# Will this change to a Trainium2 kernel pass its check?

The kernel runs 3 model parts in a row (fastc, vitl, phimoe) on the 8 cores of one Trainium2 chip. It is written with Tile and Bass and kept as a source tree under src/, which a build step joins into one file. The check builds it, runs it in the instruction-level simulator with the race detector on, and compares the outputs with a reference. The source before the change passes.

## The change

~~~diff
--- a/src/common/env.py
+++ b/src/common/env.py
@@ -17,7 +17,7 @@
         self.tc, self.nc, self.ins, self.outs, self.arena = tc, tc.nc, ins, outs, arena
         self.tile, self.bank = arena.tile, arena.bank
         self.semaphores = Semaphores(tc)
-        self.stream = None
+        self.stream, self.center_next = None, 0
         nc = self.nc
         self.zeros, self.spot = arena.tile("zeros"), arena.tile("spot")
         nc.vector.memset(self.spot[:], 0.0)
--- a/src/common/norms.py
+++ b/src/common/norms.py
@@ -3,22 +3,30 @@
     return {"fills" if first else "drains": bank}
 def norm_tasks(sec, env, t, x, ready, banks, eps, write, uses=(), round_x=True, exact=False):
     nc, (_, K, n) = env.nc, x.shape
-    half = n // 2
-    mean, var = sec.bank(banks[0]), sec.bank(banks[1])
-    xb, c, sq, shift, rstd = (t[k] for k in ("xb", "c", "sq", "var", "var" if exact else "rstd"))
-    ident, cost = (env.ident32, 0.5) if exact else (env.ident, 0.15)
+    mean, xb, c = sec.bank(banks[0]), t["xb"], t["c"]
     def product(k):
         return nc.tensor.matmul(mean[:, :n], env.mean[:], (xb if round_x else x)[:, k, :n], start=k == 0, stop=k == K - 1)
-    means, centered, squares, sums = [], [], [], []
+    means, centered = [], []
     for k in range(K):
         copy = ready[k]
         if round_x:
             copy = sec.add("scalar", 0.33, lambda k=k: nc.scalar.activation(xb[:, k, :n], x[:, k], ACT.Copy), [ready[k]], [xb, *uses])
-        means.append(sec.add("tensor", 0.09, lambda k=k: product(k), [copy, *means[-1:]], [xb, env.mean, *uses], **into(mean, k == 0)))
+        tiles = [xb, env.mean, *uses] if round_x else [env.mean, *uses]
+        means.append(sec.add("tensor", 0.09, lambda k=k: product(k), [copy, *means[-1:]], tiles, **into(mean, k == 0)))
     for k in range(K):
         sub = lambda k=k: nc.vector.tensor_tensor(c[:, k, :n], x[:, k], mean[:, :n], ALU.subtract)
         centered.append(sec.add("vector", 0.32, sub, [means[-1], ready[k]], [c, *uses], drains=mean))
-        squares.append(sec.add("scalar", 0.33, lambda k=k: nc.scalar.activation(sq[:, k, :n], c[:, k, :n], ACT.Square), [centered[k]], [c, sq]))
+    return centered_tasks(sec, env, t, c[:, :, :n], centered, banks, eps, write, [c], exact)
+def centered_tasks(sec, env, t, c, ready, banks, eps, write, uses, exact=False):
+    nc, (_, K, n) = env.nc, c.shape
+    half = n // 2
+    wide, var = sec.bank(banks[0]), sec.bank(banks[1])
+    sq, shift, rstd = (t[k] for k in ("sq", "var", "var" if exact else "rstd"))
+    ident, cost = (env.ident32, 0.5) if exact else (env.ident, 0.15)
+    squares, sums = [], []
+    for k in range(K):
+        square = lambda k=k: nc.scalar.activation(sq[:, k, :n], c[:, k, :], ACT.Square)
+        squares.append(sec.add("scalar", 0.33, square, [ready[k]], [*uses, sq]))
     def variance(k):
         for i in range(2):
             part = sq[:, k, i * half : i * half + half]
@@ -31,11 +39,16 @@
     root = sec.add("gpsimd", 0.75, lambda: nc.gpsimd.tensor_tensor(rstd[:half], shift[:half], power, ALU.pow), [shifted], [shift, rstd, env.minus_half])
     def spread():
         for i in range(2):
-            part = mean[:, i * half : i * half + half]
+            part = wide[:, i * half : i * half + half]
             out = nc.tensor.matmul(part, rstd[:half, i : i + 1].to_broadcast([half, P]), ident[:half, :half], start=True, stop=True)
         return out
-    wide = sec.add("tensor", cost, spread, [root], [rstd, ident], fills=mean)
-    return [write(k, c[:, k, :n], mean[:, :n], [wide, centered[k]], [c], mean) for k in range(K)]
+    made = sec.add("tensor", cost, spread, [root], [rstd, ident], fills=wide)
+    return [write(k, c[:, k, :], wide[:, :n], [made, ready[k]], uses, wide) for k in range(K)]
+def plain(sec, env, out, uses):
+    def write(k, c, wide, after, touched, bank):
+        times = lambda: env.nc.vector.tensor_tensor(out[:, k, : c.shape[1]], c, wide, ALU.mult)
+        return sec.add("vector", 0.3, times, after, [*touched, *uses], drains=bank)
+    return write
 def scaled(sec, env, out, n_tile, gain, bias, uses):
     nc = env.nc
     def write(k, c, wide, after, touched, bank):
--- a/src/common/section.py
+++ b/src/common/section.py
@@ -25,8 +25,8 @@
             if t.engine == "tensor":
                 start = t.end - t.cost
                 gap = start - end if end is not None else 0.0
-                if gap > 3 * ZEROS:
-                    for _ in range(min(int((gap - 2 * ZEROS) / ZEROS), 16)):
+                if gap > 0.35:
+                    for _ in range(min(int((gap - 0.2) / ZEROS + 0.5), 16)):
                         out.append(Task("tensor", ZEROS, self._zeros, (), [self.warm, self.env.zeros], 0))
                 end = t.end
             out.append(t)
@@ -44,6 +44,10 @@
         return task
     def run(self):
         order = in_order(self.tasks, self.name)
+        import os
+        if os.environ.get("SHOW") == self.name:
+            for x in order: print("T %7.2f %7.2f %-7s %5d %s" % (x.end - x.cost, x.end, x.engine, x.prio, getattr(x.emit, "__qualname__", "")[:70]))
+        if os.environ.get("SHOW"): print("SECTION", self.name, "%.1f" % max(t.end for t in order), {e: "%.1f" % sum(t.cost for t in order if t.engine == e) for e in ENGINES})
         order = order if self.warm is None else self._fill(order)
         sems, counts, done = self.env.semaphores.next(), dict.fromkeys(ENGINES, 0), {}
         for t in order:
--- /dev/null
+++ b/src/fastc/center.py
@@ -0,0 +1,34 @@
+from src.common.base import ALU, P, X
+from src.fastc import config as c
+BIASES = ("b_o", "b_pw2", "b_f2down")
+def center(sec, env, key, prio, at, sums):
+    nc, w, slot, junk, ends = env.nc, env.stream.take(key), env.stream.slots[key], env.tile("ct_junk"), []
+    means = env.tile("ct_means")
+    first = env.center_next
+    env.center_next += w.shape[1]
+    for k in range(w.shape[1]):
+        mean = means[:, first + k : first + k + 1]
+        to = junk[:, len(sums) % 2, :]
+        add = lambda k=k, mean=mean, to=to: nc.vector.tensor_scalar(to, w[:, k, :], 1.0 / c.D, 0.0, ALU.mult, ALU.add, accum_out=mean)
+        made = sec.add("vector", 0.35, add, sums[-2:-1], [slot, junk, means], prio, at=at)
+        sums.append(made)
+        less = lambda k=k, mean=mean: nc.vector.tensor_scalar_sub(w[:, k, :], w[:, k, :], mean)
+        ends.append(sec.add("vector", 0.25, less, [made], [slot, means], prio + 1))
+    return ends
+def center_biases(sec, env, groups, bank, prio, at):
+    nc, ps, small, sums, out = env.nc, sec.bank(bank), env.tile("ct_b16"), env.tile("ct_sums"), env.tile("ct_bias")
+    tiles = [g.tile for g in groups]
+    copies = [
+        sec.add("vector", 0.1, lambda i=i, g=g: nc.vector.tensor_copy(small[:, i, :], g(BIASES[i])), [], [small, *tiles], prio, at=at) for i, g in enumerate(groups)
+    ]
+    n = len(groups) * c.K
+    product = lambda: nc.tensor.matmul(ps[:, :n], env.mean[:], small[:].rearrange("p i k -> p (i k)"), start=True, stop=True)
+    made = sec.add("tensor", 0.1, product, copies, [small, env.mean], prio, fills=ps)
+    parts = ps[:, :n].rearrange("p (i k) -> p i k", k=c.K)
+    made = sec.add("vector", 0.15, lambda: nc.vector.reduce_sum(sums[:], parts, X), [made], [sums], prio, drains=ps)
+    ends = []
+    for i, g in enumerate(groups):
+        less = lambda i=i, g=g: nc.vector.tensor_scalar_sub(out[:, i, :], g(BIASES[i]), sums[:, i : i + 1])
+        ends.append(sec.add("vector", 0.1, less, [made], [out, sums, *tiles], prio))
+    return ends
+
--- a/src/fastc/conv.py
+++ b/src/fastc/conv.py
@@ -7,10 +7,12 @@
     for i in range(TAPS * c.K):
         put = lambda i=i: nc.gpsimd.tensor_scalar(out[:, i, :], env.ident[:], cols("taps", i), 0.5, ALU.mult, ALU.mult)
         sec.add("gpsimd", 0.35, put, [], [out, env.ident, cols.tile], 800, at=c.WAIT)
-def gated(sec, env, cols, h, ready, mask, banks):
+def halved_bias(sec, env, made):
+    half, bias = env.tile("cv_half"), env.tile("pw1_bias")
+    sec.add("vector", 0.1, lambda: env.nc.vector.tensor_scalar_mul(half[:], bias[:, c.K :], 0.5), [made], [half, bias], 860)
+def gated(sec, env, h, ready, mask, banks):
     nc, w = env.nc, env.stream.take("fastc_pw1")
-    u, halved, gate, value = (env.tile(n) for n in ("cv_u", "cv_half", "cv_gate", "cv_value"))
-    half = sec.add("gpsimd", 0.1, lambda: nc.gpsimd.tensor_scalar_mul(halved[:], cols("b_pw1")[:, c.K :], 0.5), [], [halved, cols.tile])
+    u, bias, halved, gate, value = (env.tile(n) for n in ("cv_u", "pw1_bias", "cv_half", "cv_gate", "cv_value"))
     ring, place, ends = [sec.bank(b) for b in banks], [None, None], []
     for d in range(c.K):
         outs = []
@@ -24,8 +26,8 @@
             if j == 0:
                 act = lambda d=d, ps=ring[i]: nc.scalar.activation(gate[:, d % 2, :], ps[:, : c.WIDE], ACT.Tanh, bias=halved[:, d : d + 1], scale=0.5)
             else:
-                act = lambda d=d, ps=ring[i]: nc.scalar.activation(value[:, d % 2, :], ps[:, : c.WIDE], ACT.Identity, bias=cols("b_pw1", d))
-            outs.append(sec.add("scalar", 0.36, act, [made, half, place[d % 2]], [gate, value, halved, cols.tile], drains=ring[i]))
+                act = lambda d=d, ps=ring[i]: nc.scalar.activation(value[:, d % 2, :], ps[:, : c.WIDE], ACT.Identity, bias=bias[:, d : d + 1])
+            outs.append(sec.add("scalar", 0.36, act, [made, place[d % 2]], [gate, value, halved, bias], drains=ring[i]))
         times = lambda d=d: nc.vector.scalar_tensor_tensor(u[:, d, :], gate[:, d % 2, :], 1.0, value[:, d % 2, :], ALU.add, ALU.mult)
         place[d % 2] = sec.add("vector", 0.3, times, outs, [u, gate, value])
         edge = lambda d=d: nc.vector.tensor_tensor(u[:, d, 132:140], u[:, d, 132:140], mask[:], ALU.mult)
@@ -50,8 +52,8 @@
         silu = lambda: nc.scalar.activation(out[:, k, :n], n_tile[:, k, :n], ACT.Silu, bias=cols("b_dw", k), scale=cols("g_dw", k))
         return sec.add("scalar", 0.36, silu, [first], [n_tile, out, cols.tile])
     return write
-def project_out(sec, env, cols, s, ready, x, out, banks):
-    nc, w, ends = env.nc, env.stream.take("fastc_pw2"), []
+def project_out(sec, env, s, ready, x, out, banks):
+    nc, w, bias, ends = env.nc, env.stream.take("fastc_pw2"), env.tile("ct_bias"), []
     for d in range(c.K):
         ps = sec.bank(banks[d])
         def run(d=d, ps=ps):
@@ -60,8 +62,8 @@
             return last
         made = sec.add("tensor", pe(c.K * c.OWN), run, ready, [s, env.stream.slots["fastc_pw2"]], fills=ps)
         add = lambda d=d, ps=ps: nc.vector.scalar_tensor_tensor(
-            out[:, d, :], ps[:, : c.OWN], cols("b_pw2", d), x[:, d, 4 : 4 + c.OWN], ALU.add, ALU.add
+            out[:, d, :], ps[:, : c.OWN], bias[:, 1, d : d + 1], x[:, d, 4 : 4 + c.OWN], ALU.add, ALU.add
         )
-        ends.append(sec.add("vector", 0.35, add, [made], [out, x, cols.tile], drains=ps))
+        ends.append(sec.add("vector", 0.35, add, [made], [out, x, bias], drains=ps))
     return ends
 
--- a/src/fastc/ffn.py
+++ b/src/fastc/ffn.py
@@ -3,7 +3,7 @@
 from src.common.norms import into
 from src.fastc import config as c
 M = c.FF // P
-def feed_forward(sec, env, cols, which, h, h_ready, base, base_ready, out, banks):
+def feed_forward(sec, env, bias, which, h, h_ready, base, base_ready, out, banks, down_ready=()):
     nc, n, hid, stream = env.nc, out.shape[2], env.tile(f"{which}_hid"), env.stream
     up_banks, down_banks = ([sec.bank(b) for b in ring] for ring in banks)
     active, ends, part = [], [], M // c.UP_LOADS[which]
@@ -15,8 +15,8 @@
                 last = nc.tensor.matmul(ps[:, :n], w[:, k, at : at + P], h[:, k, :n], start=k == 0, stop=k == c.K - 1)
             return last
         made = sec.add("tensor", pe(c.K * n), up, h_ready, [h, stream.slots[key]], fills=up_banks[i])
-        silu = lambda m=m, ps=up_banks[i]: nc.scalar.activation(hid[:, m, :n], ps[:, :n], ACT.Silu, bias=cols(f"b_{which}up", m))
-        active.append(sec.add("scalar", 0.05 + act(n), silu, [made], [hid, cols.tile], drains=up_banks[i]))
+        silu = lambda m=m, ps=up_banks[i]: nc.scalar.activation(hid[:, m, :n], ps[:, :n], ACT.Silu, bias=bias[1][:, m : m + 1])
+        active.append(sec.add("scalar", 0.05 + act(n), silu, [made], [hid, bias[0]], drains=up_banks[i]))
     for d in range(c.K):
         i, made = d % len(down_banks), None
         for g in range(0, M, 4):
@@ -25,7 +25,7 @@
                 for k in range(g, g + 4):
                     last = nc.tensor.matmul(ps[:, :n], w[:, k % 8, d * P : d * P + P], hid[:, k, :n], start=k == 0, stop=k == M - 1)
                 return last
-            made = sec.add("tensor", pe(4 * n), down, [active[g + 3], made], [hid, stream.slots[key]], **into(down_banks[i], g == 0))
+            made = sec.add("tensor", pe(4 * n), down, [active[g + 3], made, *down_ready[g : g + 4]], [hid, stream.slots[key]], **into(down_banks[i], g == 0))
         add = lambda d=d, ps=down_banks[i]: nc.vector.scalar_tensor_tensor(out[:, d, :], ps[:, :n], 0.5, base[:, d, :n], ALU.mult, ALU.add)
         ends.append(sec.add("vector", 0.35, add, [made, base_ready[d]], [out, base], drains=down_banks[i]))
     return ends
--- a/src/fastc/first.py
+++ b/src/fastc/first.py
@@ -5,7 +5,7 @@
 def first_half(env, cols, h, base, raw):
     sec, one, two = env.section("fastc_first", warm=7), cols["f_one"], cols["f_two"]
     x = env.tile("x1")
-    ends = ffn.feed_forward(sec, env, one, "f1", h, [], base, [None] * fc.K, x, ((0, 1, 2), (3, 4)))
+    ends = ffn.feed_forward(sec, env, (one.tile, one("b_f1up")), "f1", h, [], base, [None] * fc.K, x, ((0, 1, 2), (3, 4)))
     out, n, rot = env.tile("qkv_h"), env.tile("ln_n"), env.tile("rot")
     turned = [two.turn_tasks(sec, 6, 4.0), *inputs.table_tasks(sec, env, raw, 6, 10.0), *fh.arrange_weights(sec, env, 12.0)]
     write = scaled(sec, env, out, n, two("g_a"), two("b_a"), [two.tile])
--- /dev/null
+++ b/src/fastc/fold.py
@@ -0,0 +1,28 @@
+from src.common.base import ALU, P
+from src.common.norms import into
+from src.fastc import config as c
+PLAN_OF = {"pw1": ("c", 8), "f2up": ("f2", 16)}
+def fold(sec, env, gains, biases, name, keys, bank, prio, at):
+    nc, ps, norm, blocks = env.nc, sec.bank(bank), PLAN_OF[name][0], PLAN_OF[name][1]
+    small, out, w = env.tile(f"{name}_b16"), env.tile(f"{name}_bias"), [env.stream.take(k) for k in keys]
+    slots, each = [env.stream.slots[k] for k in keys], blocks // len(keys)
+    rounded = sec.add("vector", 0.1, lambda: nc.vector.tensor_copy(small[:], gains(f"b_{norm}")), [], [small, gains.tile], prio)
+    products, done = [], []
+    for i, slot in enumerate(slots):
+        for first in range(0, each, 4):
+            def columns(i=i, first=first):
+                for m in range(first, first + 4):
+                    for k in range(c.K):
+                        to = ps[:, i * each + m : i * each + m + 1]
+                        last = nc.tensor.matmul(to, w[i][:, k, m * P : m * P + P], small[:, k : k + 1], start=k == 0, stop=k == c.K - 1)
+                return last
+            made = sec.add("tensor", 0.45, columns, [rounded, *products[-1:]], [slot, small], prio, at=at, **into(ps, not products))
+            products.append(made)
+        tasks = []
+        for k in range(c.K):
+            scale = lambda i=i, k=k: nc.vector.tensor_scalar_mul(w[i][:, k, :], w[i][:, k, :], gains(f"g_{norm}", k))
+            tasks.append(sec.add("vector", 0.35, scale, [made], [slot, gains.tile], prio + 0.2))
+        done.append(tasks)
+    add = lambda: nc.vector.tensor_tensor(out[:], ps[:, :blocks], biases(f"b_{name}"), ALU.add)
+    return done, sec.add("vector", 0.12, add, products[-1:], [out, biases.tile], prio + 0.1, drains=ps)
+
--- a/src/fastc/mix.py
+++ b/src/fastc/mix.py
@@ -1,10 +1,10 @@
 from src.common.base import ALU, P
 from src.common.costs import pe
 from src.fastc import config as c
-def project_out(sec, env, cols, got, x, out, banks):
+def project_out(sec, env, got, x, out, banks):
     nc, w = env.nc, env.stream.take("fastc_o")
     up = lambda: nc.vector.tensor_copy(got[c.HEAD :, 0::2, :], got[: c.HEAD, 1::2, :])
-    moved, ends = sec.add("vector", 0.6, up, [], [got], at=4.5), []
+    moved, ends, bias = sec.add("vector", 0.4, up, [], [got], at=4.5), [], env.tile("ct_bias")
     for d in range(c.K):
         ps = sec.bank(banks[d])
         def run(d=d, ps=ps):
@@ -12,7 +12,7 @@
                 last = nc.tensor.matmul(ps[:, : c.WIDE], w[:, j, d * P : d * P + P], got[:, 2 * j, :], start=j == 0, stop=j == c.K - 1)
             return last
         made = sec.add("tensor", pe(c.K * c.WIDE), run, [moved], [got, env.stream.slots["fastc_o"]], fills=ps)
-        add = lambda d=d, ps=ps: nc.vector.scalar_tensor_tensor(out[:, d, :], ps[:, : c.WIDE], cols("b_o", d), x[:, d, :], ALU.add, ALU.add)
-        ends.append(sec.add("vector", 0.35, add, [made], [out, x, cols.tile], drains=ps))
+        add = lambda d=d, ps=ps: nc.vector.scalar_tensor_tensor(out[:, d, :], ps[:, : c.WIDE], bias[:, 0, d : d + 1], x[:, d, :], ALU.add, ALU.add)
+        ends.append(sec.add("vector", 0.35, add, [made], [out, x, bias], drains=ps))
     return ends
 
--- a/src/fastc/plan.py
+++ b/src/fastc/plan.py
@@ -22,7 +22,7 @@
     "f1_h": (_COLS, BF16, "start", "f1"),
     "f1_base": (_COLS, F32, "start", "f1"),
     "f1_hid": ((c.FF // 128, c.WIDE), BF16, "f1", "f1"),
-    "x1": (_COLS, F32, "f1", "tail"),
+    "x1": (_COLS, F32, "f1", "f1"),
     "qkv_h": (_COLS, BF16, "f1", "f1"),
     "swap": ((128,), BF16, "start", "f1"),
     "norm_ones": ((c.HEADS, 2 * c.HEADS), BF16, "start", "f1"),
@@ -44,9 +44,19 @@
     "mix_send": ((c.HEADS, c.WIDE), BF16, "att", "e2"),
     "mix_all": ((c.HEADS, c.WIDE), BF16, "e1", "tail"),
     "taps": ((36, 128), BF16, "f1", "tail"),
+    "ct_junk": ((2, c.D), BF16, "att", "tail"),
+    "ct_means": ((24,), F32, "att", "tail"),
+    "ct_b16": ((3, c.K), BF16, "att", "att"),
+    "ct_sums": ((3,), F32, "att", "att"),
+    "ct_bias": ((3, c.K), F32, "att", "tail"),
+    "pw1_b16": ((c.K,), BF16, "att", "tail"),
+    "pw1_bias": ((8,), F32, "att", "tail"),
+    "f2up_b16": ((c.K,), BF16, "tail", "tail"),
+    "f2up_bias": ((16,), F32, "tail", "tail"),
+    "cv_c": (_COLS, F32, "tail", "tail"),
     "x2": (_COLS, F32, "tail", "tail"),
     "cv_h": (_COLS, BF16, "tail", "tail"),
-    "cv_half": ((c.K,), F32, "tail", "tail"),
+    "cv_half": ((c.K,), F32, "att", "tail"),
     "cv_gate": ((2, c.WIDE), F32, "tail", "tail"),
     "cv_value": ((2, c.WIDE), F32, "tail", "tail"),
     "cv_u": (_COLS, BF16, "tail", "tail"),
--- a/src/fastc/tail.py
+++ b/src/fastc/tail.py
@@ -1,43 +1,51 @@
 from concourse import mybir
 from src.common.base import ACT
-from src.common.norms import norm_tasks, norm_tiles, scaled
+from src.common.norms import centered_tasks, norm_tasks, norm_tiles, plain, scaled
 from src.fastc import config as fc
 from src.fastc import conv, ffn, finish, mix
+from src.fastc.center import center
+from src.fastc.fold import fold
 from src.phimoe import keys as pk
 from src.vitl import config as vc
 from src.vitl import fold as vf
-from src.vitl import heads as vh
 def tail(env, cols, got, edge, taps):
-    sec, two, three = env.section("fastc_tail", warm=7), cols["f_two"], cols["f_three"]
-    sec.idle(20, 7)
+    sec, three = env.section("fastc_tail", warm=7), cols["f_three"]
+    sec.idle(18, 7)
     sec.preload(ACT.Silu)
-    vh.prepare(sec, env, 900)
     pk.prepare(sec, env, cols["p_cols"])
-    t, n, x1, x2, x3, x4 = (norm_tiles(env), *(env.tile(k) for k in ("ln_n", "x1", "x2", "x3", "x4")))
-    ends = mix.project_out(sec, env, two, got, x1, x2, (0, 1, 2, 3))
+    t, n, c1, x2, x3, x4 = (norm_tiles(env), *(env.tile(k) for k in ("ln_n", "ln_c", "x2", "x3", "x4")))
+    folded, bias = fold(sec, env, three, three, "f2up", [f"fastc_f2up{i}" for i in range(fc.UP_LOADS["f2"])], 7, 2000, 5.0)
+    sums = []
+    down_ready = [task for i in range(2) for task in center(sec, env, f"fastc_f2down{i}", 3000, 6.0, sums)]
+    ends = mix.project_out(sec, env, got, c1, x2, (0, 1, 2, 3))
     h = env.tile("cv_h")
-    ready = norm_tasks(sec, env, t, x2, ends, (5, 6), fc.EPS, scaled(sec, env, h, n, two("g_c"), two("b_c"), [two.tile]), [x2])
-    vf.fold_biases(sec, env, cols["v_cols"], 6, 20.0)
-    vf.fold_weights(sec, env, cols["v_cols"], 900, 38.0)
-    ready = conv.gated(sec, env, three, h, ready, edge, (0, 1, 2, 3))
+    ready = centered_tasks(sec, env, t, x2[:], ends, (5, 6), fc.EPS, plain(sec, env, h, [h]), [x2])
+    ready = conv.gated(sec, env, h, ready, edge, (0, 1, 2, 3))
     y, ends = conv.convolve(sec, env, taps, ready, (0, 1))
     s = env.tile("cv_s")
-    ready = norm_tasks(sec, env, t, y, ends, (5, 6), fc.EPS, conv.activated(sec, env, three, s, n), [y])
-    ends = conv.project_out(sec, env, three, s, ready, x2, x3, (0, 1, 2, 3))
-    half, base = env.tile("f2_half"), env.tile("f2_base")
-    halved = sec.add("gpsimd", 0.1, lambda: env.nc.gpsimd.tensor_scalar_mul(half[:], three("b_f2down"), 0.5), [], [half, three.tile])
+    ready = norm_tasks(sec, env, {**t, "c": env.tile("cv_c")}, y, ends, (5, 6), fc.EPS, conv.activated(sec, env, three, s, n), [y])
+    ends = conv.project_out(sec, env, s, ready, x2, x3, (0, 1, 2, 3))
+    half, base, centered = env.tile("f2_half"), env.tile("f2_base"), env.tile("ct_bias")
+    halved = sec.add("gpsimd", 0.1, lambda: env.nc.gpsimd.tensor_scalar_mul(half[:], centered[:, 2, :], 0.5), [], [half, centered], -7)
     add = lambda k: env.nc.gpsimd.tensor_scalar_add(base[:, k, :], x3[:, k, :], half[:, k : k + 1])
-    bases = [sec.add("gpsimd", 0.7, lambda k=k: add(k), [ends[k], halved], [base, x3, half]) for k in range(fc.K)]
+    bases = [sec.add("gpsimd", 0.7, lambda k=k: add(k), [ends[k], halved], [base, x3, half], len(sec.tasks) + 60) for k in range(fc.K)]
     h = env.tile("f2_h")
-    ready = norm_tasks(sec, env, t, x3, ends, (5, 6), fc.EPS, scaled(sec, env, h, n, three("g_f2"), three("b_f2"), [three.tile]), [x3])
-    ends = ffn.feed_forward(sec, env, three, "f2", h, ready, base, bases, x4, ((0, 1, 2), (3, 4)))
+    ready = centered_tasks(sec, env, t, x3[:], ends, (5, 6), fc.EPS, plain(sec, env, h, [h]), [x3])
+    up_ready = [*ready, bias, *(task for load in folded for task in load)]
+    up_bias = env.tile("f2up_bias")
+    ends = ffn.feed_forward(sec, env, (up_bias, up_bias), "f2", h, up_ready, base, bases, x4, ((0, 1, 2), (3, 4)), down_ready)
     y0 = env.tile("y0")
-    ready = norm_tasks(sec, env, t, x4, ends, (5, 6), fc.EPS, scaled(sec, env, y0, n, three("g_out"), three("b_out"), [three.tile]), [x4], exact=True)
+    ready = centered_tasks(sec, env, t, x4[:], ends, (5, 6), fc.EPS, scaled(sec, env, y0, n, three("g_out"), three("b_out"), [three.tile]), [x4], exact=True)
     mine = env.tile("n_mine")[:].rearrange("p (k t) -> p k t", k=vc.KY)
     def write(k, c, wide, after, touched, bank):
         times = lambda: env.nc.vector.tensor_tensor(mine[:, k, :], c, wide, mybir.AluOpType.mult)
         return sec.add("vector", 0.3, times, after, [*touched, env.tile("n_mine")], drains=bank)
-    norm_tasks(sec, env, t, y0[:, :, fc.B], ready, (5, 6), vc.EPS, write, [y0], round_x=False)
-    finish.rows(sec, env, y0, ready, (0, 1))
+    norm_tasks(sec, env, {**t, "c": env.tile("cv_c")}, y0[:, :, fc.B], ready, (5, 6), vc.EPS, write, [y0], round_x=False)
+    sec.run()
+def tail_end(env, cols):
+    sec = env.section("fastc_end", warm=7)
+    finish.rows(sec, env, env.tile("y0"), [], (0, 1))
+    vf.fold_weights(sec, env, cols, 900, 0.0)
+    vf.fold_biases(sec, env, cols, 6, 0.0)
     sec.run()
 
--- a/src/phimoe/keys.py
+++ b/src/phimoe/keys.py
@@ -16,7 +16,7 @@
         sec.add("vector" if i % 2 else "scalar", 0.9, take, [made], [out], prio, drains=ps)
 def prepare(sec, env, cols):
     nc, sin, one = env.nc, env.tile("ph_sin"), env.tile("ph_ones")
-    add = lambda run, tile: sec.add("gpsimd", 0.1, run, [], [tile, cols.tile], 950, at=34.0)
+    add = lambda run, tile: sec.add("gpsimd", 0.1, run, [], [tile, cols.tile], 950, at=20.0)
     add(lambda: nc.gpsimd.tensor_copy(sin[:64], cols("sin")[:64]), sin)
     add(lambda: nc.gpsimd.tensor_scalar_mul(sin[64:], cols("sin")[64:], -1.0), sin)
     add(lambda: nc.gpsimd.memset(one[:], 1.0), one)
--- a/src/schedule.py
+++ b/src/schedule.py
@@ -8,8 +8,10 @@
 from src.fastc import config as fc
 from src.fastc import conv, finish, gather, inputs, start
 from src.fastc import heads as fh
+from src.fastc.center import center, center_biases
 from src.fastc.first import first_half
-from src.fastc.tail import tail
+from src.fastc.fold import fold
+from src.fastc.tail import tail, tail_end
 from src.phimoe import attention as pa
 from src.phimoe import config as pc
 from src.phimoe import heads as ph
@@ -18,6 +20,7 @@
 from src.phimoe import tokens as pt
 from src.program import vectors
 from src.vitl import attention as va
+from src.vitl import heads as vh
 from src.vitl import output as vo
 from src.vitl.rest import second_layer_rest
 STAGES = ("start", "f1", "e1", "att", "e2", "tail", "e3", "vatt", "e4", "vout", "ptok", "patt", "pout")
@@ -63,7 +66,13 @@
             for i, name in enumerate(("f_three", "v_cols", "p_cols")):
                 cols[name].turn(i)
             def background(sec):
-                conv.tap_weights(sec, env, cols["f_three"], taps)
+                two, three, sums = cols["f_two"], cols["f_three"], []
+                center_biases(sec, env, (two, three, three), 7, 800, 8.0)
+                center(sec, env, "fastc_o", 810, 11.0, sums)
+                conv.tap_weights(sec, env, three, taps)
+                _, bias = fold(sec, env, two, three, "pw1", ["fastc_pw1"], 7, 850, 14.5)
+                conv.halved_bias(sec, env, bias)
+                center(sec, env, "fastc_pw2", 870, 16.5, sums)
             fa.attend(env, q, k, values, cols["f_two"], background)
             bound.redo(env, "f_at", lambda: fa.attend(env, q, k, values, cols["f_two"]))
             x.send()()
@@ -72,8 +81,10 @@
         n_all, n_mine = env.tile("n_all"), env.tile("n_mine")
         with exchange(env, ("repeat", [(n_all[:], n_mine[:], "R p f -> S p R f")])) as x:
             tail(env, cols, mix_all, env.tile("edge"), taps)
+            landed = x.send()
+            tail_end(env, cols["v_cols"])
             stream.ahead("vitl_up7")
-            x.send()()
+            landed()
         marker = mark(env, n_all)
         stream.ahead("phimoe_q1", marker)
         base = env.tile("v_base")
@@ -84,7 +95,10 @@
         y0 = nc.dram_tensor("y0_all", [fc.T, fc.D], send.dtype)
         with exchange(env, ("repeat", finish.moves(env, y0)), ("rearrange", [(got[:], send[:].rearrange("p (s t) -> p s t", s=8), "R p S f -> S p R f")])) as x:
             stored = x.send(0)
-            va.attend(env, n_all, lambda sec: pk.keys(sec, env, (4, 5), -20))
+            def ahead(sec):
+                pk.keys(sec, env, (4, 5), -20)
+                return vh.prepare(sec, env, -20)
+            va.attend(env, n_all, ahead)
             bound.redo(env, "v_at", lambda: va.attend(env, n_all))
             landed = x.send(1)
             stored()
--- a/src/vitl/attention.py
+++ b/src/vitl/attention.py
@@ -10,7 +10,7 @@
     bounded = ahead is not None
     nc, sec = env.nc, env.section("vitl_attention" if bounded else "vitl_attention_again")
     if bounded:
-        ahead(sec)
+        zeros, ones = ahead(sec)
         sec.idle(22, 7)
         sec.preload(ACT.Exp)
     rows, send, bias = env.tile("v_rows"), env.tile("vmix_send"), env.tile("b_folded")
@@ -29,13 +29,13 @@
         pieces = [[(_span(k, 4 * i, 4), 512 * i) for i in range(2)]]
         at.append(Head(q, k, env.tile(f"vv{h}"), c.ONES[h], lambda x, i: _span(x, i, 1), _span, pieces, [] if bounded else made, h))
         if bounded:
-            at[h].late = lambda end, r, h=h: [parts["q", (end - 1) // 4][0], parts["k", (r - 1) // 4][h]]
+            at[h].late = lambda end, r, h=h: [zeros[h], parts["q", (end - 1) // 4][0], parts["k", (r - 1) // 4][h]]
     steps = [(chunk, h) for chunk in chunks for h in range(2)]
     ready = att.largest(at[0], *chunks[0], 0)
     values = heads.project_values(sec, env, n, (5, 7), 1.4)
     last = values[1][-1]
     for h in range(2):
-        at[h].values = lambda r: [last]
+        at[h].values = lambda r, h=h: [last, ones[h]] if bounded else [last]
     for i, ((first, count), h) in enumerate(steps):
         after = att.largest(at[steps[i + 1][1]], *steps[i + 1][0], i + 1) if i + 1 < len(steps) else None
         def even_out(sums, inv, tasks, bank, i=i, h=h, count=count):
--- a/src/vitl/heads.py
+++ b/src/vitl/heads.py
@@ -8,10 +8,10 @@
         tasks += [fill(q, q[c.HEAD - h * c.HEAD : 2 * c.HEAD - h * c.HEAD, :], 0.0), fill(k, k[c.ONES[h] : c.ONES[h] + 1, :], 1.0)]
     return tasks
 def prepare(sec, env, prio):
-    for h in range(2):
-        k, v = (env.tile(f"v{t}{h}") for t in "kv")
-        for tile, part, value in ((k, k[c.HEAD - h * c.HEAD : 2 * c.HEAD - h * c.HEAD, :], 0.0), (v, v[:, :, c.HEAD :], 1.0)):
-            sec.add("gpsimd", 0.9, lambda part=part, value=value: env.nc.gpsimd.memset(part, value), [], [tile], prio)
+    fill = lambda tile, part, value: sec.add("gpsimd", 0.9, lambda: env.nc.gpsimd.memset(part, value), [], [tile], prio)
+    keys, values = ([env.tile(f"v{t}{h}") for h in range(2)] for t in "kv")
+    zeros = [fill(k, k[c.HEAD - h * c.HEAD : 2 * c.HEAD - h * c.HEAD, :], 0.0) for h, k in enumerate(keys)]
+    return zeros, [fill(v, v[:, :, c.HEAD :], 1.0) for v in values]
 def project(sec, env, n, banks, prio):
     nc = env.nc
     bias, done = env.tile("b_folded"), []
~~~

## Review

The change adds tiles in src/fastc/plan.py, splits the tail into two sections, and edits src/common/section.py. How does a section order tasks across engines, and what do fills and drains mean there?

~~~text
$ cat -n src/common/section.py | sed -n '1,72p'
1	from src.common.tasks import ENGINES, Task, in_order
2	ZEROS = 0.22
3	class Section:
4	    def __init__(self, env, name, warm=None):
5	        self.env, self.name, self.tasks, self.banks, self.users = env, name, [], {}, {}
6	        self.warm = None if warm is None else self.bank(warm)
7	    def bank(self, first, width=512):
8	        if first not in self.banks:
9	            self.banks[first] = self.env.bank(first, [width])
10	        return self.banks[first]
11	    def _zeros(self, bank=None):
12	        zeros, out = self.env.zeros, self.warm if bank is None else bank
13	        return self.env.nc.tensor.matmul(out[:, :512], zeros[:, :128], zeros[:], start=True, stop=True)
14	    def idle(self, count, bank, width=512):
15	        for _ in range(count):
16	            self.zeros_task(self.bank(bank, width), -9)
17	    def preload(self, func):
18	        spot = self.env.spot
19	        self.add("scalar", 1.3, lambda: self.env.nc.scalar.activation(spot[:1], spot[:1], func), [], [spot], -9)
20	    def zeros_task(self, bank, prio, at=0.0):
21	        self.add("tensor", ZEROS, lambda: self._zeros(bank), [], [self.env.zeros], prio, fills=bank, at=at)
22	    def _fill(self, order):
23	        out, end = [], None
24	        for t in order:
25	            if t.engine == "tensor":
26	                start = t.end - t.cost
27	                gap = start - end if end is not None else 0.0
28	                if gap > 3 * ZEROS:
29	                    for _ in range(min(int((gap - 2 * ZEROS) / ZEROS), 16)):
30	                        out.append(Task("tensor", ZEROS, self._zeros, (), [self.warm, self.env.zeros], 0))
31	                end = t.end
32	            out.append(t)
33	        return out
34	    def add(self, engine, cost, emit, after=(), uses=(), prio=None, fills=None, drains=None, at=0.0):
35	        drains = [] if drains is None else drains if isinstance(drains, list) else [drains]
36	        banks = [*drains, *([] if fills is None else [fills])]
37	        if fills is not None:
38	            users = self.users.setdefault(id(fills), [])
39	            after, users[:] = [*after, *users], []
40	        task = Task(engine, cost, emit, after, [*uses, *banks], len(self.tasks) if prio is None else prio, at)
41	        for bank in banks:
42	            self.users.setdefault(id(bank), []).append(task)
43	        self.tasks.append(task)
44	        return task
45	    def run(self):
46	        order = in_order(self.tasks, self.name)
47	        order = order if self.warm is None else self._fill(order)
48	        sems, counts, done = self.env.semaphores.next(), dict.fromkeys(ENGINES, 0), {}
49	        for t in order:
50	            counts[t.engine] += 1
51	            t.count = counts[t.engine]
52	            for tile in t.uses:
53	                done.setdefault(id(tile), (tile, {}))[1][t.engine] = t.count
54	        keys = {(sems[e], n): [] for e, n in counts.items() if n}
55	        for tile, last in done.values():
56	            for e, n in last.items():
57	                keys.setdefault((sems[e], n), []).append(tile)
58	        engine = lambda e: getattr(self.env.nc, e)
59	        with self.env.tc.tile_critical(name=self.name, done=keys):
60	            seen = {e: dict.fromkeys(ENGINES, 0) for e in ENGINES}
61	            for t in order:
62	                need = {}
63	                if t.engine == "gpsimd" and t.count > 1:
64	                    need["gpsimd"] = t.count - 1
65	                for d in t.after:
66	                    if d.engine != "tensor" or t.engine != "tensor":
67	                        need[d.engine] = max(need.get(d.engine, 0), d.count)
68	                for e, n in need.items():
69	                    if seen[t.engine][e] < n:
70	                        engine(t.engine).wait_ge(sems[e], n)
71	                        seen[t.engine][e] = n
72	                t.emit().then_inc(sems[t.engine], 1)
~~~

In src/common/section.py, lines 22 to 33 insert zero matmuls into the warm bank in long tensor gaps, with an empty after and no fills, and lines 61 to 72 emit waits from after, plus a wait of each later gpsimd task on the gpsimd task before it. The tail's fold uses bank 7, so: what does the in_order function do with at, prio and dependencies?

~~~text
$ cat -n src/common/tasks.py | sed -n '1,28p'
1	LATENCY = 0.07
2	ENGINES = ("tensor", "scalar", "vector", "gpsimd")
3	class Task:
4	    def __init__(self, engine, cost, emit, after, uses, prio, at=0.0):
5	        self.engine, self.cost, self.emit, self.uses, self.prio, self.at = engine, cost, emit, uses, prio, at
6	        self.after = [t for t in after if t is not None]
7	        self.end = self.count = None
8	def _reach(task, engine):
9	    return task.end + (0.0 if task.engine == engine == "tensor" else LATENCY)
10	def in_order(tasks, name):
11	    left = {e: [t for t in tasks if t.engine == e] for e in ENGINES}
12	    free, out = dict.fromkeys(ENGINES, 0.0), []
13	    while any(left.values()):
14	        best = None
15	        for e, waiting in left.items():
16	            known = [(i, t) for i, t in enumerate(waiting) if all(d.end is not None for d in t.after)]
17	            ready = [(max([free[e], t.at, *(_reach(d, e) for d in t.after)]), t.prio, i) for i, t in known]
18	            if ready:
19	                start = min(r[0] for r in ready)
20	                _, prio, i = min((r for r in ready if r[0] <= max(start, free[e]) + 1e-9), key=lambda r: r[1])
21	                if best is None or (start, prio) < best[:2]:
22	                    best = (start, prio, e, i)
23	        assert best, f"{name}: tasks wait for each other"
24	        start, _, e, i = best
25	        t = left[e].pop(i)
26	        t.end = free[e] = start + t.cost
27	        out.append(t)
28	    return out
~~~

The previous file answers ordering within a section. The tail section is made with warm=7, and its fold is given bank 7 too. The pw1 fold and center_biases now run in the attention section as background on bank 7, beside center tasks that use no bank. Does src/fastc/attention.py make its section with a warm bank, and do its own tasks use bank 7?

~~~text
$ cat -n src/fastc/attention.py | sed -n '1,54p'
1	from src.common.attention import Attention, Head
2	from src.common.bound import hint, of_norms
3	from src.common.base import ACT, ALU, P
4	from src.fastc import config as c
5	from src.fastc.place import place
6	CHUNKS = [(0, 2), (2, 3), (5, 3), (8, 2)]
7	def _tile(t, i):
8	    start = i * c.OWN if i < 8 else 8 * c.OWN + (i - 8) * P
9	    return t[:, start : start + P]
10	def _span(t, i, n):
11	    if i >= 8:
12	        return t[:, 8 * c.OWN + (i - 8) * P : 8 * c.OWN + (i - 8 + n) * P]
13	    return t[:, : 8 * c.OWN].rearrange("p (r f) -> p r f", r=8)[:, i : i + n, c.B]
14	def _gathered(sec, env, q, k, values, head):
15	    nc, apart = env.nc, env.tile("va_all")
16	    gaps = lambda x: x[: c.HEAD, : 8 * c.OWN].rearrange("p (r f) -> p r f", r=8)[:, :, c.A]
17	    flat = lambda x: x[: c.HEAD, 8 * c.OWN :].rearrange("p (r f) -> p r f", r=8)
18	    close = [sec.add("vector", 0.25, lambda x=x: nc.vector.tensor_copy(flat(x), gaps(x)), [], [x], -3, at=c.WAIT) for x in (q, k)]
19	    moved = []
20	    for i in range(4):
21	        to, src = values[32 * i : 32 * i + 32, 8:, : c.HEAD], apart[:32, i::4, : c.HEAD]
22	        moved.append(sec.add("gpsimd", 0.3, lambda to=to, src=src: nc.gpsimd.tensor_copy(to, src), [], [values, apart], -3, at=c.WAIT))
23	    head.at = c.WAIT
24	    head.late = lambda end, r: close if max(end, r) > 8 else []
25	    head.values = lambda r: moved if r > 8 else []
26	def attend(env, q, k, values, cols, background=None):
27	    bounded = background is not None
28	    nc, sec = env.nc, env.section("fastc_attention" if bounded else "fastc_attention_again")
29	    rows, send = env.tile("mix_rows"), env.tile("mix_send")
30	    pieces = [[(_span(k, 4 * i, 4), 0), (_tile(k, 8 + i), 512)] for i in range(2)]
31	    head, bound = Head(q, k, values, c.HEAD, _tile, _span, pieces), None
32	    if bounded:
33	        sec.idle(24, 7)
34	        sec.preload(ACT.Exp)
35	        _gathered(sec, env, q, k, values, head)
36	        bound = of_norms(sec, env, "f_at", env.tile("va_all"), c.HEAD, c.SCALE, 7, -4, c.WAIT)
37	    att = Attention(sec, env, "f_at", c.T // P, c.SCALE, bound)
38	    chunks = [(0, 4), (4, 4), (8, 2)] if bounded else CHUNKS
39	    ready = att.largest(head, *chunks[0], 0)
40	    for j, (first, n) in enumerate(chunks):
41	        after = att.largest(head, *chunks[j + 1], j + 1) if j + 1 < len(chunks) else None
42	        def scale(sums, inv, after, bank, j=j, n=n):
43	            wide = inv[:, :n].unsqueeze(2).to_broadcast([P, n, c.HEAD])
44	            even = lambda: nc.vector.tensor_tensor(rows[:, j % 2, :n, :], sums[:, :, : c.HEAD], wide, ALU.mult)
45	            return sec.add("vector", 0.08 + n / 15, even, after, [rows, att.t["inv"]], att.clock, drains=bank)
46	        even = att.weighted(head, first, n, ready, scale)
47	        put = lambda ps, last, first=first, n=n: place(sec, env, send, ps, first, n, last, att, cols)
48	        att.turn(lambda i, j=j: rows[:, j % 2, i, :], n, [even], c.HEAD, put)
49	        ready = after
50	    if bounded:
51	        background(sec)
52	        hint(env, "f_at")
53	    sec.run()
54	    return send
~~~

In src/common/tasks.py, order is by earliest start and then prio. Attention has no warm bank; tail does, and fold there uses the same bank 7: that is hazard one. Hazard two: lifetimes of ln_c and the ct tiles. Hazard three: centred stream slots. Which spans does src/fastc/plan.py give?

~~~text
$ cat -n src/fastc/plan.py | sed -n '1,64p'
1	from src.common.base import BF16, F32
2	from src.common import attention, bound
3	from src.fastc import config as c
4	_COLS = (c.K, c.WIDE)
5	PLAN = {
6	    "x_rows": ((2, c.D), BF16, "start", "start"),
7	    "x_normed": ((2, c.D), BF16, "start", "start"),
8	    "x_stats": ((2, 6), F32, "start", "start"),
9	    "x_aggr": ((2, 2), F32, "start", "start"),
10	    "x_root": ((2,), F32, "start", "start"),
11	    "rot_raw": ((2, 2, 32), BF16, "start", "f1"),
12	    "rot_wide": ((2, 2, 128), BF16, "start", "f1"),
13	    "rot": ((2, c.OWN), BF16, "start", "f1"),
14	    "edge": ((8,), F32, "start", "tail"),
15	    "ln_xb": (_COLS, BF16, "f1", "tail"),
16	    "ln_c": (_COLS, F32, "f1", "tail"),
17	    "ln_sq": (_COLS, BF16, "f1", "tail"),
18	    "ln_n": (_COLS, BF16, "f1", "tail"),
19	    "ln_var": ((2,), F32, "f1", "tail"),
20	    "ln_rstd": ((2,), BF16, "f1", "tail"),
21	    "f1_half": ((c.K,), F32, "start", "f1"),
22	    "f1_h": (_COLS, BF16, "start", "f1"),
23	    "f1_base": (_COLS, F32, "start", "f1"),
24	    "f1_hid": ((c.FF // 128, c.WIDE), BF16, "f1", "f1"),
25	    "x1": (_COLS, F32, "f1", "tail"),
26	    "qkv_h": (_COLS, BF16, "f1", "f1"),
27	    "swap": ((128,), BF16, "start", "f1"),
28	    "norm_ones": ((c.HEADS, 2 * c.HEADS), BF16, "start", "f1"),
29	    "w_heads": ((c.K, c.HEADS, 128), BF16, "f1", "f1"),
30	    "qk_plain": ((c.RING, c.OWN), BF16, "f1", "f1"),
31	    "qk_part": ((2, c.RING, c.OWN), F32, "f1", "f1"),
32	    "qk_square": ((c.RING, c.OWN), BF16, "f1", "f1"),
33	    "qk_send": ((c.HEADS, c.OWN), BF16, "f1", "e1"),
34	    "vb_send": ((c.HEADS, c.HEAD), BF16, "f1", "e1"),
35	    "va_send": ((c.HEADS, c.HEAD + 2), BF16, "f1", "e1"),
36	    "norm_best": ((1,), F32, "f1", "f1"),
37	    "q_all": ((c.GATHERED,), BF16, "start", "att"),
38	    "k_all": ((c.GATHERED,), BF16, "start", "att"),
39	    "va_all": ((c.HEADS, c.HEAD + 2), BF16, "start", "att"),
40	    "v_tiles": ((c.T // 128, c.HEAD + 1), BF16, "start", "att"),
41	    **attention.plan("f_at", "att"),
42	    **bound.plan("f_at", "att"),
43	    "mix_rows": ((2, 4, c.HEAD), BF16, "att", "att"),
44	    "mix_send": ((c.HEADS, c.WIDE), BF16, "att", "e2"),
45	    "mix_all": ((c.HEADS, c.WIDE), BF16, "e1", "tail"),
46	    "taps": ((36, 128), BF16, "f1", "tail"),
47	    "x2": (_COLS, F32, "tail", "tail"),
48	    "cv_h": (_COLS, BF16, "tail", "tail"),
49	    "cv_half": ((c.K,), F32, "tail", "tail"),
50	    "cv_gate": ((2, c.WIDE), F32, "tail", "tail"),
51	    "cv_value": ((2, c.WIDE), F32, "tail", "tail"),
52	    "cv_u": (_COLS, BF16, "tail", "tail"),
53	    "cv_y": ((c.K, c.OWN), F32, "tail", "tail"),
54	    "cv_s": ((c.K, c.OWN), BF16, "tail", "tail"),
55	    "x3": ((c.K, c.OWN), F32, "tail", "tail"),
56	    "f2_half": ((c.K,), F32, "tail", "tail"),
57	    "f2_h": (_COLS, BF16, "tail", "tail"),
58	    "f2_base": ((c.K, c.OWN), F32, "tail", "tail"),
59	    "f2_hid": ((c.FF // 128, c.OWN), BF16, "tail", "tail"),
60	    "x4": ((c.K, c.OWN), F32, "tail", "tail"),
61	    "y0": ((c.K, c.OWN), BF16, "tail", "tail"),
62	    "y0_b": ((c.D,), BF16, "tail", "vout"),
63	    "y0_a": ((c.D,), BF16, "tail", "vatt"),
64	}
~~~

The plan lines answer the spans. Timing of the tail decides whether a zero matmul falls after the last fold product and before its drain. Which values do WIDE, OWN, UP_LOADS, WAIT and the load order have in src/fastc/config.py?

~~~text
$ cat -n src/fastc/config.py | sed -n '1,40p'
1	from src.common.columns import plain
2	from src.common.stream import ALL, rows_of
3	T, D, FF, HEADS, HEAD = 1280, 512, 2048, 8, 64
4	K = D // 128
5	WIDE, OWN = 176, 168
6	GATHERED = 8 * OWN + 256
7	B, A = slice(0, 128), slice(136, 168)
8	EPS, SCALE = 1e-5, 0.125
9	RING = 4
10	WAIT = 6.5
11	UP_LOADS = {"f1": 4, "f2": 2}
12	def spec():
13	    return {"fastc_b_v": (("core_a", "core_b", "hbm"),)}
14	def loads(ins):
15	    w = lambda name: ins["fastc_" + name]
16	    qk = [((slice(None), i), rows_of(w(name), 0, K)) for i, name in enumerate(("w_q", "w_k"))]
17	    out = []
18	    for f in ("f1", "f2"):
19	        size = FF // UP_LOADS[f]
20	        up = [(f"{f}up{i}", ([128, K, size], [(ALL, rows_of(w(f"w_{f}up"), 0, K, size * i, size * i + size))])) for i in range(UP_LOADS[f])]
21	        down = [(f"{f}down{i}", ([128, 8, D], [(ALL, rows_of(w(f"w_{f}down"), 8 * i, 8))])) for i in range(2)]
22	        out.append(up + down)
23	    mid = [
24	        ("qk", ([128, 2, K, D], qk)),
25	        ("v", ([128, K, D], [(ALL, rows_of(w("w_v"), 0, K))])),
26	        ("o", ([128, K, D], [(ALL, rows_of(w("w_o"), 0, K))])),
27	        ("pw1", ([128, K, 1024], [(ALL, rows_of(w("w_pw1"), 0, K))])),
28	        ("pw2", ([128, K, D], [(ALL, rows_of(w("w_pw2"), 0, K))])),
29	    ]
30	    return [("fastc_" + key, load) for key, load in out[0] + mid + out[1]]
31	def vectors(ins):
32	    v = lambda name: ins["fastc_" + name]
33	    whole = lambda name: v(name).rearrange("(h e) -> h e", e=HEAD)
34	    qk = (HEADS, [((0, 64), whole("b_q")), ((64, 128), whole("b_k"))])
35	    groups = [[(n, plain(v(n))) for n in ("g_f1", "b_f1", "b_f1up", "b_f1down")]]
36	    groups.append([(n, plain(v(n))) for n in ("g_a", "b_a", "b_o", "g_c", "b_c")])
37	    groups[1] += [("b_qk", qk), ("b_v", (1, [((0, 64), v("b_v")[:].unsqueeze(0))]))]
38	    groups.append([(n, plain(v(n))) for n in ("b_pw1", "g_dw", "b_dw", "b_pw2", "g_f2", "b_f2", "b_f2up", "b_f2down", "g_out", "b_out")])
39	    groups[2] += [("taps", (36, [((0, 128), v("taps").rearrange("j (k p) -> (j k) p", p=128))]))]
40	    return groups
~~~

The configuration lines give the shapes. The cost functions set the model time of some tail tasks; others have literal costs. What do the lines of src/common/costs.py say?

~~~text
$ grep -rnE '^.*(def |return|import|=|for |with |assert|wait|clear|inc)' src/common/costs.py
1:def pe(columns):
2:    return columns / 1950
3:def act(n):
4:    return 0.15 + n / 1200
5:def dve(n):
6:    return 0.16 + n / 960
~~~

The costs weigh in the order, beside at, prio and after. The changed norms split one function, and the changed code calls it with other inputs. What does the old src/common/norms.py do in norm_tasks, the variance step and norm_tiles?

~~~text
$ cat -n src/common/norms.py | sed -n '1,67p'
1	from src.common.base import ACT, ALU, P
2	def into(bank, first):
3	    return {"fills" if first else "drains": bank}
4	def norm_tasks(sec, env, t, x, ready, banks, eps, write, uses=(), round_x=True, exact=False):
5	    nc, (_, K, n) = env.nc, x.shape
6	    half = n // 2
7	    mean, var = sec.bank(banks[0]), sec.bank(banks[1])
8	    xb, c, sq, shift, rstd = (t[k] for k in ("xb", "c", "sq", "var", "var" if exact else "rstd"))
9	    ident, cost = (env.ident32, 0.5) if exact else (env.ident, 0.15)
10	    def product(k):
11	        return nc.tensor.matmul(mean[:, :n], env.mean[:], (xb if round_x else x)[:, k, :n], start=k == 0, stop=k == K - 1)
12	    means, centered, squares, sums = [], [], [], []
13	    for k in range(K):
14	        copy = ready[k]
15	        if round_x:
16	            copy = sec.add("scalar", 0.33, lambda k=k: nc.scalar.activation(xb[:, k, :n], x[:, k], ACT.Copy), [ready[k]], [xb, *uses])
17	        means.append(sec.add("tensor", 0.09, lambda k=k: product(k), [copy, *means[-1:]], [xb, env.mean, *uses], **into(mean, k == 0)))
18	    for k in range(K):
19	        sub = lambda k=k: nc.vector.tensor_tensor(c[:, k, :n], x[:, k], mean[:, :n], ALU.subtract)
20	        centered.append(sec.add("vector", 0.32, sub, [means[-1], ready[k]], [c, *uses], drains=mean))
21	        squares.append(sec.add("scalar", 0.33, lambda k=k: nc.scalar.activation(sq[:, k, :n], c[:, k, :n], ACT.Square), [centered[k]], [c, sq]))
22	    def variance(k):
23	        for i in range(2):
24	            part = sq[:, k, i * half : i * half + half]
25	            out = nc.tensor.matmul(var[:half, i : i + 1], part, env.mean[:, :1], start=(k, i) == (0, 0), stop=(k, i) == (K - 1, 1))
26	        return out
27	    for k in range(K):
28	        sums.append(sec.add("tensor", 0.1, lambda k=k: variance(k), [squares[k], *sums[-1:]], [sq, env.mean], **into(var, k == 0)))
29	    shifted = sec.add("vector", 0.15, lambda: nc.vector.tensor_scalar_add(shift[:half], var[:half, :2], eps), [sums[-1]], [shift], drains=var)
30	    power = env.minus_half[:half].to_broadcast([half, 2])
31	    root = sec.add("gpsimd", 0.75, lambda: nc.gpsimd.tensor_tensor(rstd[:half], shift[:half], power, ALU.pow), [shifted], [shift, rstd, env.minus_half])
32	    def spread():
33	        for i in range(2):
34	            part = mean[:, i * half : i * half + half]
35	            out = nc.tensor.matmul(part, rstd[:half, i : i + 1].to_broadcast([half, P]), ident[:half, :half], start=True, stop=True)
36	        return out
37	    wide = sec.add("tensor", cost, spread, [root], [rstd, ident], fills=mean)
38	    return [write(k, c[:, k, :n], mean[:, :n], [wide, centered[k]], [c], mean) for k in range(K)]
39	def scaled(sec, env, out, n_tile, gain, bias, uses):
40	    nc = env.nc
41	    def write(k, c, wide, after, touched, bank):
42	        n = c.shape[1]
43	        first = sec.add("vector", 0.32, lambda: nc.vector.tensor_tensor(n_tile[:, k, :n], c, wide, ALU.mult), after, [*touched, n_tile], drains=bank)
44	        scale, shift = gain[:, k : k + 1], bias[:, k : k + 1]
45	        if k == 3:
46	            last = lambda: nc.scalar.activation(out[:, k, :n], n_tile[:, k, :n], ACT.Identity, bias=shift, scale=scale)
47	            return sec.add("scalar", 0.45, last, [first], [n_tile, out, *uses])
48	        engine, cost = ("gpsimd", 0.42) if k == 1 else ("vector", 0.24)
49	        last = lambda: getattr(nc, engine).tensor_scalar(out[:, k, :n], n_tile[:, k, :n], scale, shift, ALU.mult, ALU.add)
50	        return sec.add(engine, cost, last, [first], [n_tile, out, *uses], len(sec.tasks) + 6)
51	    return write
52	def inverse_root(env, out, var, eps):
53	    env.nc.vector.tensor_scalar_add(out, var, eps)
54	    env.nc.gpsimd.tensor_tensor(out, out, env.minus_half[: out.shape[0]].to_broadcast(list(out.shape)), ALU.pow)
55	def norm_rows(env, t, out, parts, eps):
56	    nc = env.nc
57	    for i, x in enumerate(parts):
58	        nc.vector.bn_stats(t["stats"][:, i, :], x)
59	    nc.vector.bn_aggr(t["aggr"][:], t["stats"][:].rearrange("p a b -> p (a b)"))
60	    inverse_root(env, t["root"][:], t["aggr"][:, 1:2], eps)
61	    for i, x in enumerate(parts):
62	        nc.vector.tensor_scalar(out[:, i, :], x, t["aggr"][:, 0:1], t["root"][:], ALU.subtract, ALU.mult)
63	def gain_bias(env, out, n, gain, bias):
64	    for k in range(n.shape[1]):
65	        env.nc.vector.tensor_scalar(out[:, k], n[:, k], gain[:, k : k + 1], bias[:, k : k + 1], ALU.mult, ALU.add)
66	def norm_tiles(env):
67	    return {n: env.tile(f"ln_{n}") for n in ("xb", "c", "sq", "var", "rstd")}
~~~

The norm code shows which tiles the centring leaves behind. Hazards one and three still stand. Which tiles and banks does the old src/fastc/conv.py touch in gated, convolve, activated and project_out, and in what order do its tensor tasks come?

~~~text
$ cat -n src/fastc/conv.py | sed -n '1,66p'
1	from src.common.costs import pe
2	from src.common.base import ACT, ALU, P
3	from src.fastc import config as c
4	TAPS = 9
5	def tap_weights(sec, env, cols, out):
6	    nc = env.nc
7	    for i in range(TAPS * c.K):
8	        put = lambda i=i: nc.gpsimd.tensor_scalar(out[:, i, :], env.ident[:], cols("taps", i), 0.5, ALU.mult, ALU.mult)
9	        sec.add("gpsimd", 0.35, put, [], [out, env.ident, cols.tile], 800, at=c.WAIT)
10	def gated(sec, env, cols, h, ready, mask, banks):
11	    nc, w = env.nc, env.stream.take("fastc_pw1")
12	    u, halved, gate, value = (env.tile(n) for n in ("cv_u", "cv_half", "cv_gate", "cv_value"))
13	    half = sec.add("gpsimd", 0.1, lambda: nc.gpsimd.tensor_scalar_mul(halved[:], cols("b_pw1")[:, c.K :], 0.5), [], [halved, cols.tile])
14	    ring, place, ends = [sec.bank(b) for b in banks], [None, None], []
15	    for d in range(c.K):
16	        outs = []
17	        for j, m in enumerate((d + c.K, d)):
18	            i = (2 * d + j) % len(ring)
19	            def run(m=m, ps=ring[i]):
20	                for k in range(c.K):
21	                    last = nc.tensor.matmul(ps[:, : c.WIDE], w[:, k, m * P : m * P + P], h[:, k, :], start=k == 0, stop=k == c.K - 1)
22	                return last
23	            made = sec.add("tensor", pe(c.K * c.WIDE), run, ready, [h, env.stream.slots["fastc_pw1"]], fills=ring[i])
24	            if j == 0:
25	                act = lambda d=d, ps=ring[i]: nc.scalar.activation(gate[:, d % 2, :], ps[:, : c.WIDE], ACT.Tanh, bias=halved[:, d : d + 1], scale=0.5)
26	            else:
27	                act = lambda d=d, ps=ring[i]: nc.scalar.activation(value[:, d % 2, :], ps[:, : c.WIDE], ACT.Identity, bias=cols("b_pw1", d))
28	            outs.append(sec.add("scalar", 0.36, act, [made, half, place[d % 2]], [gate, value, halved, cols.tile], drains=ring[i]))
29	        times = lambda d=d: nc.vector.scalar_tensor_tensor(u[:, d, :], gate[:, d % 2, :], 1.0, value[:, d % 2, :], ALU.add, ALU.mult)
30	        place[d % 2] = sec.add("vector", 0.3, times, outs, [u, gate, value])
31	        edge = lambda d=d: nc.vector.tensor_tensor(u[:, d, 132:140], u[:, d, 132:140], mask[:], ALU.mult)
32	        ends.append(sec.add("vector", 0.09, edge, [place[d % 2]], [u, mask]))
33	    return ends
34	def convolve(sec, env, taps, ready, banks):
35	    nc, u, y, ends = env.nc, env.tile("cv_u"), env.tile("cv_y"), []
36	    for d in range(c.K):
37	        ps = sec.bank(banks[d % len(banks)])
38	        def run(d=d, ps=ps):
39	            for j in range(TAPS):
40	                last = nc.tensor.matmul(ps[:, : c.OWN], taps[:, j * c.K + d, :], u[:, d, j : j + c.OWN], start=j == 0, stop=j == TAPS - 1)
41	            return last
42	        made = sec.add("tensor", pe(TAPS * c.OWN), run, [ready[d]], [u, taps], fills=ps)
43	        ends.append(sec.add("vector", 0.35, lambda d=d, ps=ps: nc.vector.tensor_copy(y[:, d, :], ps[:, : c.OWN]), [made], [y], drains=ps))
44	    return y, ends
45	def activated(sec, env, cols, out, n_tile):
46	    nc = env.nc
47	    def write(k, centered, wide, after, touched, bank):
48	        n = centered.shape[1]
49	        first = sec.add("vector", 0.32, lambda: nc.vector.tensor_tensor(n_tile[:, k, :n], centered, wide, ALU.mult), after, [*touched, n_tile], drains=bank)
50	        silu = lambda: nc.scalar.activation(out[:, k, :n], n_tile[:, k, :n], ACT.Silu, bias=cols("b_dw", k), scale=cols("g_dw", k))
51	        return sec.add("scalar", 0.36, silu, [first], [n_tile, out, cols.tile])
52	    return write
53	def project_out(sec, env, cols, s, ready, x, out, banks):
54	    nc, w, ends = env.nc, env.stream.take("fastc_pw2"), []
55	    for d in range(c.K):
56	        ps = sec.bank(banks[d])
57	        def run(d=d, ps=ps):
58	            for k in range(c.K):
59	                last = nc.tensor.matmul(ps[:, : c.OWN], w[:, k, d * P : d * P + P], s[:, k, :], start=k == 0, stop=k == c.K - 1)
60	            return last
61	        made = sec.add("tensor", pe(c.K * c.OWN), run, ready, [s, env.stream.slots["fastc_pw2"]], fills=ps)
62	        add = lambda d=d, ps=ps: nc.vector.scalar_tensor_tensor(
63	            out[:, d, :], ps[:, : c.OWN], cols("b_pw2", d), x[:, d, 4 : 4 + c.OWN], ALU.add, ALU.add
64	        )
65	        ends.append(sec.add("vector", 0.35, add, [made], [out, x, cols.tile], drains=ps))
66	    return ends
~~~

The conv lines settle the tail's middle. The new residual is ln_c from first_half. Does src/fastc/first.py write ln_c once, as the centred x1?

~~~text
$ cat -n src/fastc/first.py | sed -n '1,14p'
1	from src.common.norms import norm_tasks, norm_tiles, scaled
2	from src.fastc import config as fc
3	from src.fastc import ffn, inputs
4	from src.fastc import heads as fh
5	def first_half(env, cols, h, base, raw):
6	    sec, one, two = env.section("fastc_first", warm=7), cols["f_one"], cols["f_two"]
7	    x = env.tile("x1")
8	    ends = ffn.feed_forward(sec, env, one, "f1", h, [], base, [None] * fc.K, x, ((0, 1, 2), (3, 4)))
9	    out, n, rot = env.tile("qkv_h"), env.tile("ln_n"), env.tile("rot")
10	    turned = [two.turn_tasks(sec, 6, 4.0), *inputs.table_tasks(sec, env, raw, 6, 10.0), *fh.arrange_weights(sec, env, 12.0)]
11	    write = scaled(sec, env, out, n, two("g_a"), two("b_a"), [two.tile])
12	    ready = norm_tasks(sec, env, norm_tiles(env), x, ends, (5, 6), fc.EPS, write, [x])
13	    fh.project(sec, env, two, rot, env.tile("w_heads"), out, [*ready, *turned], ((0, 1, 2), (3, 4), (6, 0), (5,)))
14	    sec.run()
~~~

The first half settles the residual. Background work in the attention takes bank 7. Which banks and widths do scores, wide, line and sum_banks cover there?

~~~text
$ cat -n src/common/attention.py | sed -n '1,25p'
1	from src.common.costs import act, dve, pe
2	from src.common.norms import into
3	from src.common.base import ACT, ALU, BF16, F32, P, X
4	RING = 8
5	WIDE, SCORES, SUMS, LINE = (0, 2), (4, 5), 6, 7
6	def plan(name, stage):
7	    shapes = {"p": ((RING, 512), BF16), "low": ((8, 4), BF16), "best": ((8, 4, 2), F32), "inv": ((8, 4), F32)}
8	    return {f"{name}_{k}": (*shape, stage, stage) for k, shape in shapes.items()}
9	class Head:
10	    def __init__(self, q, k, v, row, tile, span, pieces, after=(), index=0):
11	        self.q, self.k, self.v, self.row, self.tile, self.span, self.pieces, self.after, self.index = q, k, v, row, tile, span, pieces, list(after), index
12	        self.at = 0.0
13	        self.late = lambda end, r: []
14	        self.values = lambda r: []
15	class Attention:
16	    def __init__(self, sec, env, name, tiles, scale, bound=None):
17	        self.sec, self.env, self.tiles, self.scale = sec, env, tiles, scale
18	        self.t = {k: env.tile(f"{name}_{k}") for k in ("p", "low", "best", "inv")}
19	        self.bound, self.chunks = bound, 0
20	        self.wide = [sec.bank(b, 1024) for b in WIDE] if bound is None else []
21	        sums, line = ((SUMS,), LINE) if bound is None else ((4, 5), 6)
22	        self.scores = [sec.bank(b) for b in SCORES] if bound is None else [sec.bank(b, 1024) for b in WIDE]
23	        self.sum_banks, self.line = [sec.bank(b) for b in sums], sec.bank(line)
24	        self.free = [None] * RING
25	        self.pieces = self.steps = 0
~~~

In a bounded attention the scores take banks 0 to 3, sums 4 and 5 and line 6, so background on bank 7 shares it with the idle matmuls and of_norms of src/fastc/attention.py lines 33 and 36, which are tasks of the section too. In the tail, fold's bank 7 is the warm bank. Do the docs say that the race detector orders PSUM accesses by semaphores rather than by time?

~~~text
$ grep -rnE '[Rr]ace detector|happens.before|vector clock' docs
(library or docs, not printed)
~~~

Yes: docs/trainium-docs/memories/02-psum.md, line 206, says that the simulator's detector demands semaphore order between two engines in one PSUM bank and quadrant. That weighs on the tail's fold in warm bank 7. Not read: the arena total and the clearing of the section semaphores. Is an unordered zero matmul what the check reports?

## Verdict

1. The change puts fold of fastc_f2up into tail, on bank 7. The tail section has warm=7, so Section.bank gives the same bank to _fill. The old tail put its bias fold on bank 6.
2. section.py lines 22 to 33 insert zero matmuls there after scheduling, with empty after; lines 38 to 42 never record them as bank users. They neither wait for fold's vector add nor make it wait.
3. From the printed costs, the last fold product likely ends near 8.6, and add likely runs near 8.7. spread likely ends near 9.75, while pw1 matmuls wait for the plain writes until about 11.15. That gap exceeds 0.35, so zeros follow spread. spread waits for root, which waits for shifted. The PSUM rule should report the pair. An earlier filler would also erase the sums.
4. Attention background: the bounded attention has no warm bank; its idle matmuls, of_norms and the background share bank 7 as recorded tasks, ordered by fills and drains. Closed.
5. ln_c lives f1 to tail, and the convolution's norm writes cv_c. Closed. f2down and f2up consumers receive down_ready and up_ready. Closed.
6. Open, weighed lower: arena total and semaphore clearing.

Forecast: data race.

## The check

~~~text
tile_stack_fastc_vitl_phimoe.py: 49 modules, 1890 lines
E   concourse.bass_interp.WorkerRaceCondition: Worker process crashed during simulation: 1 (exit code 1), 2 (exit code 1), 3 (exit code 1), 4 (exit code 1), 5 (exit code 1), 6 (exit code 1), 7 (exit code 1), 8 (exit code 1)
E   Worker 1 raised bass_rust.PsumBankConflict: PSUM bank conflict (core 0): DVE READ(bank7_1968) and the earlier PE WRITE(bank7_1968) both use PSUM bank 7, partitions 0-31, and nothing orders them: the earlier instruction is PE instruction #637 and engine DVE is only synchronized with PE instructions through #634. Two engines may not access one 2048-byte PSUM bank within the same 32-partition quadrant at the same time, reads included and whether or not their bytes overlap (here partitions 0-127 on PE and 0-127 on DVE): the bank is one single-ported RAM per partition and the hardware does not arbitrate. On trn2 the NEFF runs to completion and NRT reports TRAINIUM_NC_ERROR_TYPE_PSUM_COLLISION (NRT_EXEC_COMPLETED_WITH_ERR, code 1004), a colliding read can return corrupted data and a colliding Activation or DVE write is mostly dropped; measured for every pairing of a PE write, an Activation read or write and a DVE read or write in one block, clean across quadrants and across banks. Order the two with a semaphore wait, or put them on different banks. (neuron-cc's scheduler fences such pa
E   Prior Instruction I-2151 :  PE Matmult out=[dt.float32@bank7_1968_set:[[512, 128], [1, 512]]] in=[dt.bfloat16@zeros_100_set:[[512, 128], [1, 512]], dt.bfloat16@zeros_100_set:[[512, 128], [1, 128]]] start_tensor_calc=True stop_tensor_calc=True tile_size=(128, 128) tile_position=(0, 0)  update:S[tensor_tasks0]++1 layer=timed_kernel
E   Current Instruction I-2142 : DVE TensorTensor wait:S[tensor_tasks0]>=95 out=[dt.float32@f2up_bias_1975_set:[[16, 128], [1, 16]]] in=[dt.float32@bank7_1968_set:[[512, 128], [1, 16]], dt.float32@f_three_117_set+28:[[92, 128], [1, 16]]] op=AluOpType.add  update:S[vector_tasks0]++1 layer=timed_kernel
E   Prior WRITE AP: PhysicalAccessPattern(ap=[[512, 128], [1, 512]], offset=0, dtype=dt.float32, dynamic_ap_info=None, memref='bank7_1968', memsetref='bank7_1968_set', shape_register=None, bass_ap=None)
E   Current READ AP: PhysicalAccessPattern(ap=[[512, 128], [1, 16]], offset=0, dtype=dt.float32, dynamic_ap_info=None, memref='bank7_1968', memsetref='bank7_1968_set', shape_register=None, bass_ap=None)
E   Prior Instruction Traceback:
E     File "test_sim_stack_fastc_vitl_phimoe.py", line 1161, in test_tile_stack_fastc_vitl_phimoe
E       _rtest()
E     File "test_sim_stack_fastc_vitl_phimoe.py", line 867, in test_tile_stack_fastc_vitl_phimoe
E       _ret = tile_stack_fastc_vitl_phimoe_kernel(tc, ins, outs)
E     File "src/main.py:23, in tile_stack_fastc_vitl_phimoe_kernel
E       schedule__run(env)
E     File "src/schedule.py:83, in schedule__run
E       fastc_tail__tail(env, cols, mix_all, env.tile("edge"), taps)
E     File "src/fastc/tail.py:44, in fastc_tail__tail
E       sec.run()
E     File "src/common/section.py:76, in run
E       t.emit().then_inc(sems[t.engine], 1)
E     File "src/common/section.py:13, in _zeros
E       return self.env.nc.tensor.matmul(out[:, :512], zeros[:, :128], zeros[:], start=True, stop=True)
E   Current Instruction Traceback:
E     File "test_sim_stack_fastc_vitl_phimoe.py", line 1161, in test_tile_stack_fastc_vitl_phimoe
E       _rtest()
E     File "test_sim_stack_fastc_vitl_phimoe.py", line 867, in test_tile_stack_fastc_vitl_phimoe
E       _ret = tile_stack_fastc_vitl_phimoe_kernel(tc, ins, outs)
E     File "src/main.py:23, in tile_stack_fastc_vitl_phimoe_kernel
E       schedule__run(env)
E     File "src/schedule.py:83, in schedule__run
E       fastc_tail__tail(env, cols, mix_all, env.tile("edge"), taps)
E     File "src/fastc/tail.py:44, in fastc_tail__tail
E       sec.run()
E     File "src/common/section.py:76, in run
E       t.emit().then_inc(sems[t.engine], 1)
E     File "src/fastc/fold.py:26, in <lambda>
E       add = lambda: nc.vector.tensor_tensor(out[:], ps[:, :blocks], biases(f"b_{name}"), common_base__ALU.add)
E   (The other workers' errors are in this exception's `raised`, and on stderr.)
1 failed
~~~

## Finding the cause

The run answers yes: the vector add in fold is not ordered with an earlier zero matmul in bank 7. In the printed tail, banks 0 to 3, 5 and 6 go to projections, convolution and norms, and bank 4 goes first to the down products of feed_forward. Does fold on bank 4 make the check pass?

PsumBankConflict names bank 7: the vector read I-2142 of src/fastc/fold.py line 26 waits for tensor_tasks0 at 95, while the zero matmul I-2151 of src/common/section.py line 13 writes the same bank later in the tensor stream. The change gives the tail's fold bank 7, which Section("fastc_tail", warm=7) also uses. _fill inserts its zeros after in_order has placed the tasks, with an empty after, and they are not users of the bank. The add therefore waits for the last product, but no zero matmul waits for the add. Where the tensor engine reaches the filler before the add runs, the two meet, and the sums can be erased. The line that set it off is the fold call in src/fastc/tail.py, with bank argument 7.

~~~diff
--- a/src/fastc/tail.py
+++ b/src/fastc/tail.py
@@ -14,7 +14,7 @@
     sec.preload(ACT.Silu)
     pk.prepare(sec, env, cols["p_cols"])
     t, n, c1, x2, x3, x4 = (norm_tiles(env), *(env.tile(k) for k in ("ln_n", "ln_c", "x2", "x3", "x4")))
-    folded, bias = fold(sec, env, three, three, "f2up", [f"fastc_f2up{i}" for i in range(fc.UP_LOADS["f2"])], 7, 2000, 5.0)
+    folded, bias = fold(sec, env, three, three, "f2up", [f"fastc_f2up{i}" for i in range(fc.UP_LOADS["f2"])], 4, 2000, 5.0)
     sums = []
     down_ready = [task for i in range(2) for task in center(sec, env, f"fastc_f2down{i}", 3000, 6.0, sums)]
     ends = mix.project_out(sec, env, got, c1, x2, (0, 1, 2, 3))
~~~

The conflict on bank 7 should go away. The down products of feed_forward fill bank 4 and are added later, so fills makes them wait for fold's add. The check likely passes; semaphore clearing, unread, remains the lesser risk.

~~~text
tile_stack_fastc_vitl_phimoe.py: 49 modules, 1890 lines
Relative error of output 0 in the simulator: 4.649e-03
Relative error of output 1 in the simulator: 5.400e-03
Relative error of output 2 in the simulator: 6.205e-03
1 passed
~~~

## Why

In the changed src/fastc/tail.py, the f2up fold was given bank 7, while the fastc_tail section has warm=7. In src/common/section.py, _fill adds zero matmuls to the warm bank after in_order, with an empty after. The vector add at src/fastc/fold.py line 26 was synchronized with PE instructions only through #634, and nothing ordered it with zero matmul I-2151, PE instruction #637. The run raised PsumBankConflict on bank7_1968 for this pair. Moving that one fold call to bank 4, with nothing else altered, made the check pass.

In these runs the f2up fold, whose sums a vector add reads, failed on the tail section's warm bank 7 and held on bank 4; the vitl bias fold was on bank 6, in a section with warm bank 7, both before the change and in the version that passed.

Read before the verdict: src/common/section.py:1-72, src/common/tasks.py:1-28, src/fastc/attention.py:1-54, src/fastc/plan.py:1-64, src/fastc/config.py:1-40, src/common/norms.py:1-67, src/fastc/conv.py:1-66, src/fastc/first.py:1-14, src/common/attention.py:1-25.
